# Will this change to a Trainium2 kernel pass its check?

The kernel runs 3 model parts in a row (switch, bloom560, glmedge) on the 8 cores of one Trainium2 chip. It is written with Tile and Bass and kept as a source tree under src/, which a build step joins into one file. The check builds it, runs it in the instruction-level simulator with the race detector on, and compares the outputs with a reference. The source before the change passes.

## The change

~~~diff
--- a/src/common/exchange.py
+++ b/src/common/exchange.py
@@ -2,32 +2,38 @@
 from concourse.replica_groups import get_cc_xor_peer_info
 from src.common.arena import BF
 from src.common.kernel import CORES
-def exchange(k, parts, **pattern):
-    sent = k.nc.gpsimd.remote_dma_broadcast_local_sem_inc * len(parts)
-    with k.tc.collective(replica_groups=CORES, shared_outs=[out for out, _ in parts], sems=len(parts) + 1) as cc:
+def exchange(k, parts, then=None, moves=(), **pattern):
+    n, sent = len(parts), k.nc.gpsimd.remote_dma_broadcast_local_sem_inc * len(parts)
+    outs = [out for out, _ in parts] + [every for _, every, _ in moves]
+    with k.tc.collective(replica_groups=CORES, shared_outs=outs, sems=n + 1 + len(moves)) as cc:
         for (out, in_), sem in zip(parts, cc.sems):
-            inc = cc.remote_dma_broadcast_einops(out, in_, remote_sem=sem, local_sem=cc.sems[-1], **pattern)
+            inc = cc.remote_dma_broadcast_einops(out, in_, remote_sem=sem, local_sem=cc.sems[n], **pattern)
             cc.wait_inc(sem, inc, acquire=[out])
-        cc.wait_inc(cc.sems[-1], sent, acquire_for_writing=[in_ for _, in_ in parts], block_collective=True)
+        cc.wait_inc(cc.sems[n], sent, acquire_for_writing=[in_ for _, in_ in parts], block_collective=True)
+        if then:
+            then()
+            send_to_rank0(k, cc, moves, cc.sems[n + 1 :])
 def on_rank0(k, work):
     for arm in k.tc.SwitchCoreId([mybir.EngineType.SP], n=128):
         if arm.logical % 8 == 0:
             work()
 def to_rank0(k, moves):
-    tc = k.tc
-    with tc.collective(replica_groups=CORES, shared_outs=[every for _, every, _ in moves], sems=len(moves), stream=moves[0][0].tensor.name) as cc:
-        for arm in tc.SwitchCoreId([mybir.EngineType.Pool], n=128):
-            rank = arm.logical % 8
-            if rank:
-                peer = get_cc_xor_peer_info(arm.logical, rank, node_id_4=arm.node_id_4)
-                route = dict(pid=peer.peer_pid, routing_id=peer.peer_routing_id, dma_engine_mask=peer.peer_dma_mask)
-                for (part, _, place), sem in zip(moves, cc.sems):
-                    cc.remote_dma(place(rank), part, remote_sem=sem, **route)
-                continue
+    with k.tc.collective(replica_groups=CORES, shared_outs=[every for _, every, _ in moves], sems=len(moves), stream=moves[0][0].tensor.name) as cc:
+        send_to_rank0(k, cc, moves, cc.sems, barrier=True)
+def send_to_rank0(k, cc, moves, sems, barrier=False):
+    for arm in k.tc.SwitchCoreId([mybir.EngineType.Pool], n=128):
+        rank = arm.logical % 8
+        if rank:
+            peer = get_cc_xor_peer_info(arm.logical, rank, node_id_4=arm.node_id_4)
+            route = dict(pid=peer.peer_pid, routing_id=peer.peer_routing_id, dma_engine_mask=peer.peer_dma_mask)
+            for (part, _, place), sem in zip(moves, sems):
+                cc.remote_dma(place(rank), part, remote_sem=sem, **route)
+            continue
+        if barrier:
             cc.wait_entry_barrier(synchronizes=[])
-            masks = [get_cc_xor_peer_info(arm.logical ^ r, r, node_id_4=arm.node_id_4).peer_dma_mask for r in range(1, 8)]
-            for (_, every, _), sem in zip(moves, cc.sems):
-                cc.wait_inc(sem, sum(mask.bit_count() for mask in masks), acquire=[every])
+        masks = [get_cc_xor_peer_info(arm.logical ^ r, r, node_id_4=arm.node_id_4).peer_dma_mask for r in range(1, 8)]
+        for (_, every, _), sem in zip(moves, sems):
+            cc.wait_inc(sem, sum(mask.bit_count() for mask in masks), acquire=[every])
 class Rows:
     def __init__(self, k, tile, out):
         self.k, self.tile = k, tile
@@ -47,9 +53,9 @@
     def own(self):
         for tile, _, cols in self.tiles:
             self.k.nc.scalar.dma_start(out=self.out[0:16, cols], in_=tile[0:16, :])
-    def send(self):
+    def moves(self):
         place = lambda every: lambda rank: every[16 * rank : 16 * rank + 16, :]
-        to_rank0(self.k, [(tile[0:16, :], every[:, :], place(every)) for tile, every, _ in self.tiles])
+        return [(tile[0:16, :], every[:, :], place(every)) for tile, every, _ in self.tiles]
     def store(self):
         for _, every, cols in self.tiles:
             self.k.nc.sync.dma_start(out=self.out[16:, cols], in_=every[16:, :])
--- a/src/common/stream.py
+++ b/src/common/stream.py
@@ -1,4 +1,4 @@
-RING = 16
+RING = 8
 class Stream:
     def __init__(self, tc):
         self.queue = tc.nc.sync
--- a/src/glmedge/front.py
+++ b/src/glmedge/front.py
@@ -17,17 +17,18 @@
     one = dve(v.tensor_copy(a.y1b[:, lo:mid], a.ps[:, lo:mid]))
     finished(k, dve, "y1b")
     dve.wait(v, one)
-    first = dve(mean_square(nc, v, a.junk3[:], a.y1b[:, lo:mid], R, a.r3[:, 0:1]))
+    dve.wait(v, dve(mean_square(nc, v, a.junk3[:], a.y1b[:, lo:mid], R, a.r3[:, 0:1])))
+    first = dve(v.tensor_scalar(a.r3[:, 0:1], a.r3[:, 0:1], EPS, None, op0=ALU.add))
     beside()
-    dve.wait(v, first)
     pe.wait(s, done[1])
-    act.wait(v, act(mean_square(nc, s, a.gate3[:, 0:512], a.ps[:, mid:hi], R, a.r3[:, 1:2])))
-    total = dve(v.tensor_scalar(a.r3[:, 0:1], a.r3[:, 0:1], a.r3[:, 1:2], EPS, op0=ALU.add, op1=ALU.add))
+    squared = act(mean_square(nc, s, a.gate3[:, 0:512], a.ps[:, mid:hi], R, a.r3[:, 1:2]))
+    act.wait(v, squared)
     two = dve(v.tensor_copy(a.y1b[:, mid:hi], a.ps[:, mid:hi]))
     finished(k, dve, "y1b")
-    dve.wait(s, total)
-    act.wait(s, act(s.activation(a.r3[:, 0:1], a.r3[:, 0:1], ACTF.Ln)))
-    rstd = act(s.activation(a.r3[:, 0:1], a.r3[:, 0:1], ACTF.Exp, scale=-0.5))
+    act.wait(s, squared)
+    dve.wait(s, first)
+    act.wait(s, act(s.activation(a.r3[:, 1:2], a.r3[:, 1:2], ACTF.Ln, bias=a.r3[:, 0:1])))
+    rstd = act(s.activation(a.r3[:, 0:1], a.r3[:, 1:2], ACTF.Exp, scale=-0.5))
     dve.wait(v, two)
     return rstd
 def scale(k, rstd):
--- a/src/schedule.py
+++ b/src/schedule.py
@@ -30,9 +30,7 @@
         y1.send()
         glm.feed(k)
         on_rank0(k, lambda: (y1.own(), y1.store()))
-        exchange(k, [(a.parts3_0[:], a.part3_0[:]), (a.parts3_1[:], a.part3_1[:])], rearrange="R (S j) f -> S (R j) f", sizes=dict(j=16))
-        glm.finish(k)
-        y2.own()
-        y2.send()
+        parts = [(a.parts3_0[:], a.part3_0[:]), (a.parts3_1[:], a.part3_1[:])]
+        exchange(k, parts, lambda: (glm.finish(k), y2.own()), y2.moves(), rearrange="R (S j) f -> S (R j) f", sizes=dict(j=16))
         on_rank0(k, y2.store)
 
--- a/src/switch/outproj.py
+++ b/src/switch/outproj.py
@@ -21,10 +21,13 @@
     for i, (lo, hi) in enumerate(WIDE):
         pe.wait(s, ticks[i])
         squared = act(mean_square(nc, s, a.junk_s[:, lo:hi], a.ps[:, lo:hi], D, a.rr[:, i : i + 1]))
-    act.wait(v, squared)
-    dve.wait(s, dve(v.tensor_scalar(a.rr[:, 0:1], a.rr[:, 0:1], a.rr[:, 1:2], EPS, op0=ALU.add, op1=ALU.add)))
-    act.wait(s, act(s.activation(a.rr[:, 0:1], a.rr[:, 0:1], ACTF.Ln)))
-    rstd = act(s.activation(a.rr[:, 0:1], a.rr[:, 0:1], ACTF.Exp, scale=-0.5))
+        if i == 0:
+            act.wait(v, squared)
+            first = dve(v.tensor_scalar(a.rr[:, 0:1], a.rr[:, 0:1], EPS, None, op0=ALU.add))
+    act.wait(s, squared)
+    dve.wait(s, first)
+    act.wait(s, act(s.activation(a.rr[:, 1:2], a.rr[:, 1:2], ACTF.Ln, bias=a.rr[:, 0:1])))
+    rstd = act(s.activation(a.rr[:, 0:1], a.rr[:, 1:2], ACTF.Exp, scale=-0.5))
     warm(k, 6, 6)
     act.wait(v, rstd)
     act.wait(s, rstd)
@@ -37,5 +40,4 @@
             rows = a.ps[:, 1024 * (h + 1) + lo : 1024 * (h + 1) + hi]
             pe.wait(eng, pe(nc.tensor.matmul(rows, a.sel[:, h, :], a.h1[:, lo:hi], start=True, stop=True)))
             c(copy(a.sent[:, h, lo:hi], rows))
-    warm(k, 6, 9)
 
--- a/src/switch/route.py
+++ b/src/switch/route.py
@@ -9,6 +9,7 @@
     st.load(a.gown, a.gown[:], src(g, k.pid_sp * 256, (2048, 4), (8, 32), (1, 8)))
 def masks(k):
     nc, a, v, dve, ps = k.nc, k.a, k.nc.vector, k.dve, k.a.bank(7)
+    warm(k, 6, 1)
     v.tensor_copy(a.gownf[:], a.gown[:])
     v.tensor_scalar(a.mall[:], a.gall[:], 0.0, None, op0=ALU.not_equal)
     dve.wait(v, dve(v.tensor_scalar(a.counti[:, 1:2], a.counti[:, 0:1], 2, 7, op0=ALU.logical_shift_right, op1=ALU.bitwise_and)))
@@ -18,7 +19,6 @@
     v.tensor_copy(a.mine[:, 0:1], a.sums[:, bass.ds(k.pid, 1)])
     dve.wait(v, dve(v.tensor_scalar(a.owner[:], a.count[:, 0:8].unsqueeze(2).broadcast_to([128, 8, 16]), a.core[:], None, op0=ALU.is_equal)))
     dve.wait(nc.tensor, dve(v.tensor_tensor(a.split[:], a.owner[:, :, 0:8], a.sums[:].unsqueeze(1).broadcast_to([128, 8, 8]), op=ALU.mult)))
-    warm(k, 6, 2)
     nc.tensor.matmul(ps[:, 0:8], a.below[:], a.mown[:], start=True, stop=True)
     nc.tensor.matmul(ps[:, 16:17], a.owner[:].rearrange("p d j -> p (d j)"), a.mine[:, 0:1], start=True, stop=True)
     k.pe.wait(v, k.pe(nc.tensor.matmul(ps[0:1, 64:128], a.ones[:, 0:1], a.split[:].rearrange("p r c -> p (r c)"), start=True, stop=True)))
--- a/src/switch/sections.py
+++ b/src/switch/sections.py
@@ -109,15 +109,16 @@
         outproj.begin(k)
         touch(k, pe="wo1", act="sent", dve="h1", bank=6, spare=5)
         warm(k, 6, 2)
-        ticks = outproj.project(k)
-        outproj.select(k, ticks)
+        constants.build_rows(k)
+        route.gated(k)
+        k.dve(k.nc.vector.tensor_copy(a.gm1f[:], a.gm1[:]))
+        ready = route.receiver(k)
+        outproj.select(k, outproj.project(k))
         finished(k, k.act, "sent")
         finished(k, k.dve, "sent")
         resume(k)
-        constants.build_rows(k)
-        route.gated(k)
-        k.dve(k.nc.vector.tensor_copy(a.gm1f[:], a.gm1[:]))
-        route.turn(k, route.receiver(k))
+        route.turn(k, ready)
+        warm(k, 6, 8)
 def expert(k):
     nc, a = k.nc, k.a
     with section(
@@ -127,8 +128,8 @@
         dve="ps gm1f hc relu1 hid1 eo back alibi2 slope2 ga2 gx2 gm2 bm2 ga2f gx2f gm2f bm2f wqkv2 wext2",
         pool="hid1 alibi2",
     ):
-        touch(k, pe="compact", act="hc relu1", dve="hid1")
-        warm(k, 5, 5)
+        touch(k, pe="compact", act="hc relu1", dve="hid1", spare=5)
+        warm(k, 6, 5)
         tail = k.pool(nc.gpsimd.memset(a.hid1[:, :, experts.SLOTS :], 0.0))
         got_down = load.load_expert(k, "down")
         bloom_load.load_out_projection(k, (1,))
~~~

## Review

The hunks in src/switch/sections.py move build_rows, route.gated and route.receiver ahead of outproj.select, move the touch spare, and change warm banks. Which touch and warm calls, with which banks, surround the moved calls?

~~~text
$ cat -n src/switch/sections.py | sed -n '84,163p'
84	        k.dve.wait(nc.vector, sides)
85	        own = qkv.own(k, 0, queries)
86	        first_v = qkv.project_v(k, 0, x, range(2, 4))
87	        keys.append(qkv.keys(k, 1, second_k, on_act=True))
88	        first_v = qkv.values(k, 0, first_v, ones)
89	        for ticket in got_b:
90	            nc.vector.wait_ge(*ticket)
91	        k.pool.wait(nc.vector, zeros)
92	        k.pool.wait(nc.scalar, zeros)
93	        k.pool.wait(nc.tensor, late)
94	        attention.Attention(k, x, ones, {0: [*keys, (k.dve, own)], 1: [(k.act, first_v)]}).run()
95	def dispatch(k):
96	    a = k.a
97	    with section(
98	        k, "switch_dispatch",
99	        pe="ps ident selg compact xo got1 wo1 sel h1 zeros below mown owner mine ones split blocks nrowb",
100	        act="ps zeros junk_s rr h1",
101	        dve="ps gown gownf mown rank sel pos16 selg gall mall sums mine core owner split nrow nrowb cnt ncmax row16 same16 counti gm1 gm1f val compact count comb expand h1 rr",
102	    ):
103	        rest(k, "mix1")
104	        bloom_load.load_up(k, (1,))
105	        bloom_load.load_out_projection(k, (0,))
106	        route.masks(k)
107	        route.sender(k)
108	        finished(k, k.dve, "flag")
109	        outproj.begin(k)
110	        touch(k, pe="wo1", act="sent", dve="h1", bank=6, spare=5)
111	        warm(k, 6, 2)
112	        ticks = outproj.project(k)
113	        outproj.select(k, ticks)
114	        finished(k, k.act, "sent")
115	        finished(k, k.dve, "sent")
116	        resume(k)
117	        constants.build_rows(k)
118	        route.gated(k)
119	        k.dve(k.nc.vector.tensor_copy(a.gm1f[:], a.gm1[:]))
120	        route.turn(k, route.receiver(k))
121	def expert(k):
122	    nc, a = k.nc, k.a
123	    with section(
124	        k, "switch_experts",
125	        pe="ps sent_in compact hc w_e_gate w_e_up hid1 w_e_down expand eo zeros",
126	        act="ps zeros gm1f hc relu1 eo back wraw2 ga2f wqkv2",
127	        dve="ps gm1f hc relu1 hid1 eo back alibi2 slope2 ga2 gx2 gm2 bm2 ga2f gx2f gm2f bm2f wqkv2 wext2",
128	        pool="hid1 alibi2",
129	    ):
130	        touch(k, pe="compact", act="hc relu1", dve="hid1")
131	        warm(k, 5, 5)
132	        tail = k.pool(nc.gpsimd.memset(a.hid1[:, :, experts.SLOTS :], 0.0))
133	        got_down = load.load_expert(k, "down")
134	        bloom_load.load_out_projection(k, (1,))
135	        bloom_load.load_up(k, (3, 4, 5, 6))
136	        ready = experts.compaction(k)
137	        aside = prepare.alongside(k)
138	        hid = experts.gate_up(k, ready, aside)
139	        for _ in aside:
140	            pass
141	        experts.expand(k, hid, experts.down(k, hid, tail, got_down))
~~~

The lines show dispatch touching bank 6 with spare 5, and expert calling touch with no bank or spare argument and warm on bank 5; the change gives that touch spare=5 and moves that warm to bank 6. Where are touch and warm defined, and which bank and count arguments do the warm calls pass?

~~~text
$ grep -rnE 'def (touch|warm|finished|resume|rest|section|receiver|turn|gated|build_rows|begin|project|select|compaction|mean_square)\b|warm\(k|RING|spare' src
src/bloom560/sections.py:11:def begin(k):
src/bloom560/sections.py:33:        warm(k, 3, 14)
src/bloom560/sections.py:53:        warm(k, 2, 4)
src/bloom560/sections.py:72:        warm(k, 3, 10)
src/bloom560/front.py:7:    warm(k, 4, 8)
src/bloom560/outproj.py:8:def begin(k):
src/bloom560/outproj.py:14:def project(k):
src/bloom560/outproj.py:24:    warm(k, 3, 8)
src/bloom560/attention.py:22:    def turn(self, u, *only):
src/bloom560/qkv.py:9:    def project(self, m, steps=range(KIN), free=()):
src/bloom560/qkv.py:33:    def turn(self):
src/switch/experts.py:4:def compaction(k):
src/switch/sections.py:22:        warm(k, 3, 10)
src/switch/sections.py:110:        touch(k, pe="wo1", act="sent", dve="h1", bank=6, spare=5)
src/switch/sections.py:111:        warm(k, 6, 2)
src/switch/sections.py:131:        warm(k, 5, 5)
src/switch/route.py:21:    warm(k, 6, 2)
src/switch/route.py:27:    warm(k, 6, 3)
src/switch/route.py:44:def gated(k):
src/switch/route.py:50:def receiver(k):
src/switch/route.py:69:def turn(k, ready):
src/switch/front.py:35:    def turn(self, j):
src/switch/outproj.py:7:def begin(k):
src/switch/outproj.py:10:def project(k):
src/switch/outproj.py:18:def select(k, ticks):
src/switch/outproj.py:28:    warm(k, 6, 6)
src/switch/outproj.py:40:    warm(k, 6, 9)
src/switch/attention.py:27:    def turn(self, u, *only):
src/switch/qkv.py:15:def project(k, m, n, tokens):
src/common/norm.py:6:def mean_square(nc, engine, junk, x, n, out):
src/common/warm.py:2:def warm(k, bank, n):
src/common/warm.py:6:def touch(k, pe="", act="", dve="", bank=7, spare=6):
src/common/warm.py:11:        cells = [column(name) for name in names.split()] + [k.a.bank(spare)[row : row + 1, 0:1]]
src/common/stream.py:1:RING = 16
src/common/stream.py:5:        self.ring = [tc.alloc_semaphore(f"load{i}") for i in range(RING)]
src/common/stream.py:6:        self.next, self.counts, self.done = 0, [0] * RING, {}
src/common/stream.py:8:        self.counts, self.done = [0] * RING, {}
src/common/stream.py:11:        self.next = (i + 1) % RING
src/common/stream.py:22:def rest(k, name):
src/common/stream.py:24:def resume(k):
(52 lines in all)
~~~

The list answers that in part: touch and warm lie in src/common/warm.py, and route.py warms bank 6 at lines 21 and 27. Which cells of which bank do touch and warm write, on which engines, and what waits tie the engines together there?

~~~text
$ cat -n src/common/warm.py | sed -n '1,40p'
1	from src.common.kernel import ACTF
2	def warm(k, bank, n):
3	    out = k.a.bank(bank) if isinstance(bank, int) else bank
4	    for _ in range(n):
5	        k.nc.tensor.matmul(out, k.a.zeros[:, 0:128], k.a.zeros[:], start=True, stop=True)
6	def touch(k, pe="", act="", dve="", bank=7, spare=6):
7	    nc, column = k.nc, k.a.first_column
8	    for name in pe.split():
9	        nc.tensor.matmul(k.a.bank(bank)[0:1, 0:1], column(name), k.a.zeros[:, 0:1], start=True, stop=True)
10	    for names, eng, c, row in ((act, nc.scalar, k.act, 0), (dve, nc.vector, k.dve, 32)):
11	        cells = [column(name) for name in names.split()] + [k.a.bank(spare)[row : row + 1, 0:1]]
12	        for cell in cells:
13	            rows = slice(0, 128) if cell.shape[0] == 128 else slice(row, row + 1)
14	            last = eng.activation(cell, k.a.zeros[rows, 0:1], ACTF.Copy) if eng is nc.scalar else eng.memset(cell, 0.0)
15	        c.wait(eng, c(last))
16	    return k.dve.n
~~~

The same list gave route.py's gated, receiver and turn; the sections.py hunk moves the calls of gated and receiver ahead of outproj.select. Which banks, tiles and waits do these functions use, and what does receiver return for turn?

~~~text
$ cat -n src/switch/route.py | sed -n '1,80p'
1	import concourse.bass as bass
2	from src.common.arena import BF
3	from src.common.kernel import ALU, AX, src
4	from src.common.warm import warm
5	from src.switch.config import SLOTS, WINDOW
6	def load_gates(k):
7	    g, st, a = k.ins["switch_gates"], k.stream, k.a
8	    st.load(a.gall, a.gall[:], g[:, :].rearrange("(p i) c -> p i c", i=8))
9	    st.load(a.gown, a.gown[:], src(g, k.pid_sp * 256, (2048, 4), (8, 32), (1, 8)))
10	def masks(k):
11	    nc, a, v, dve, ps = k.nc, k.a, k.nc.vector, k.dve, k.a.bank(7)
12	    v.tensor_copy(a.gownf[:], a.gown[:])
13	    v.tensor_scalar(a.mall[:], a.gall[:], 0.0, None, op0=ALU.not_equal)
14	    dve.wait(v, dve(v.tensor_scalar(a.counti[:, 1:2], a.counti[:, 0:1], 2, 7, op0=ALU.logical_shift_right, op1=ALU.bitwise_and)))
15	    v.tensor_copy(a.core[:], a.counti[:, 1:2])
16	    v.tensor_scalar(a.mown[:], a.gown[:], 0.0, None, op0=ALU.not_equal)
17	    dve.wait(v, dve(v.tensor_reduce(a.sums[:], a.mall[:].rearrange("p i c -> p c i"), axis=AX.X, op=ALU.add)))
18	    v.tensor_copy(a.mine[:, 0:1], a.sums[:, bass.ds(k.pid, 1)])
19	    dve.wait(v, dve(v.tensor_scalar(a.owner[:], a.count[:, 0:8].unsqueeze(2).broadcast_to([128, 8, 16]), a.core[:], None, op0=ALU.is_equal)))
20	    dve.wait(nc.tensor, dve(v.tensor_tensor(a.split[:], a.owner[:, :, 0:8], a.sums[:].unsqueeze(1).broadcast_to([128, 8, 8]), op=ALU.mult)))
21	    warm(k, 6, 2)
22	    nc.tensor.matmul(ps[:, 0:8], a.below[:], a.mown[:], start=True, stop=True)
23	    nc.tensor.matmul(ps[:, 16:17], a.owner[:].rearrange("p d j -> p (d j)"), a.mine[:, 0:1], start=True, stop=True)
24	    k.pe.wait(v, k.pe(nc.tensor.matmul(ps[0:1, 64:128], a.ones[:, 0:1], a.split[:].rearrange("p r c -> p (r c)"), start=True, stop=True)))
25	def sender(k):
26	    nc, a, v, dve, pe, ps = k.nc, k.a, k.nc.vector, k.dve, k.pe, k.a.bank(7)
27	    warm(k, 6, 3)
28	    dve(v.tensor_copy(a.nrowb[:, 0:1], ps[:, 16:17]))
29	    v.tensor_copy(a.nrow[:, 0:1], ps[:, 16:17])
30	    v.tensor_copy(a.cnt[0:1, :], ps[0:1, 64:128])
31	    ranks = dve(v.scalar_tensor_tensor(a.rank[:], ps[:, 0:8], 1.0, a.mown[:], op0=ALU.add, op1=ALU.mult))
32	    dve.wait(nc.tensor, ranks)
33	    before = pe(nc.tensor.matmul(ps[:, 17:18], a.blocks[:], a.nrowb[:, 0:1], start=True, stop=True))
34	    dve.wait(v, ranks)
35	    dve.wait(v, dve(v.tensor_scalar(a.rank[:], a.rank[:], -1.0, None, op0=ALU.add)))
36	    wide = lambda x: x.unsqueeze(2).broadcast_to([128, 8, 16])
37	    for h in range(2):
38	        sel, pos = a.sel[:, h, :].rearrange("p (c j) -> p c j", c=8), a.pos16[:, h, :].unsqueeze(1).broadcast_to([128, 8, 16])
39	        last = v.tensor_tensor(sel, wide(a.rank[:]), pos, op=ALU.is_equal)
40	    dve(last)
41	    pe.wait(v, before)
42	    v.tensor_copy(a.nrow[:, 1:2], ps[:, 17:18])
43	    overflow(k)
44	def gated(k):
45	    a, v = k.a, k.nc.vector
46	    for h in range(2):
47	        sel, selg = (x[:, h, :].rearrange("p (c j) -> p c j", c=8) for x in (a.sel, a.selg))
48	        last = v.tensor_tensor(selg, sel, a.gown[:].unsqueeze(2).broadcast_to([128, 8, 16]), op=ALU.mult)
49	    return k.dve(last)
50	def receiver(k):
51	    a, v, dve = k.a, k.nc.vector, k.dve
52	    dve.wait(v, dve.n)
53	    v.tensor_scalar(a.val[:, 0, :], a.row16[:], a.nrow[:, 0:1], None, op0=ALU.is_lt)
54	    dve.wait(v, dve(v.tensor_scalar(a.val[:, 1, :], a.row16[:], a.nrow[:, 1:2], 1.0, op0=ALU.add, op1=ALU.add)))
55	    dve.wait(v, dve(v.tensor_tensor(a.val[:, 0, :], a.val[:, 0, :], a.val[:, 1, :], op=ALU.mult)))
56	    dve.wait(v, dve(v.tensor_scalar(a.val[:, 0, :], a.val[:, 0, :], -1.0, None, op0=ALU.add)))
57	    v.tensor_scalar(a.compact[:, 0, :], a.count[:], a.val[:, 0, 0:1], None, op0=ALU.is_equal)
58	    return dve(v.tensor_scalar(a.compact[:, 1, :], a.count[:], a.val[:, 0, 1:2], None, op0=ALU.is_equal))
59	def overflow(k):
60	    a, v, dve = k.a, k.nc.vector, k.dve
61	    one = lambda i: a.ncmax[0:1, i : i + 1]
62	    v.tensor_reduce(one(9), a.cnt[0:1, :], axis=AX.X, op=ALU.max)
63	    dve.wait(v, dve(v.tensor_reduce(a.ncmax[0:1, 0:8], a.cnt[0:1, :].rearrange("p (r c) -> p c r", c=8), axis=AX.X, op=ALU.add)))
64	    dve.wait(v, dve(v.tensor_reduce(one(8), a.ncmax[0:1, 0:8], axis=AX.X, op=ALU.max)))
65	    dve.wait(v, dve(v.tensor_scalar(one(8), one(8), float(SLOTS), None, op0=ALU.is_gt)))
66	    dve.wait(v, dve(v.tensor_scalar(one(9), one(9), float(WINDOW), None, op0=ALU.is_gt)))
67	    dve.wait(v, dve(v.tensor_tensor(one(10), one(8), one(9), op=ALU.max)))
68	    dve(v.tensor_copy(a.flag[0:1, 0:1], one(10)))
69	def turn(k, ready):
70	    nc, a, v = k.nc, k.a, k.nc.vector
71	    bank = a.bank(7, dtype=BF)
72	    k.dve.wait(nc.tensor, ready)
73	    for h in range(2):
74	        nc.tensor.transpose(bank[:, 128 * h : 128 * h + 128], a.selg[:, h, :], a.ident[:])
75	        for s in range(2):
76	            last = nc.tensor.transpose(bank[:, 256 + 256 * s + 128 * h : 384 + 256 * s + 128 * h], a.compact[:, h, 128 * s : 128 * s + 128], a.ident[:])
77	    k.pe.wait(v, k.pe(last))
78	    v.tensor_copy(a.comb[:].rearrange("p h t -> p (h t)"), bank[:, 0:256])
79	    k.dve(v.tensor_copy(a.expand[:].rearrange("p s h t -> p (s h t)"), bank[:, 256:768]))
~~~

warm.py shows warm writes a full bank by matmul from zeros, and touch writes row 0 of the spare bank on scalar and row 32 on vector. route.py shows turn writing bank 7, and receiver waiting for a bare dve.n. Which columns of ps do outproj.project and select write and read, and with which waits?

~~~text
$ cat -n src/switch/outproj.py | sed -n '1,45p'
1	from src.common.arena import BF
2	from src.common.kernel import ACTF, ALU
3	from src.common.norm import mean_square
4	from src.common.warm import warm
5	from src.switch.config import D, EPS
6	WIDE = ((0, 512), (512, 768))
7	def begin(k):
8	    for lo, hi in WIDE:
9	        k.nc.tensor.matmul(k.a.ps[:, lo:hi], k.a.ident[:], k.a.xo[:, lo:hi], start=True, stop=False)
10	def project(k):
11	    nc, a = k.nc, k.a
12	    ticks = []
13	    for lo, hi in WIDE:
14	        for r in range(8):
15	            last = nc.tensor.matmul(a.ps[:, lo:hi], a.got1[:, r, :], a.wo1[:, r, lo:hi], start=False, stop=r == 7)
16	        ticks.append(k.pe(last))
17	    return ticks
18	def select(k, ticks):
19	    nc, a, pe, act, dve = k.nc, k.a, k.pe, k.act, k.dve
20	    v, s = nc.vector, nc.scalar
21	    for i, (lo, hi) in enumerate(WIDE):
22	        pe.wait(s, ticks[i])
23	        squared = act(mean_square(nc, s, a.junk_s[:, lo:hi], a.ps[:, lo:hi], D, a.rr[:, i : i + 1]))
24	    act.wait(v, squared)
25	    dve.wait(s, dve(v.tensor_scalar(a.rr[:, 0:1], a.rr[:, 0:1], a.rr[:, 1:2], EPS, op0=ALU.add, op1=ALU.add)))
26	    act.wait(s, act(s.activation(a.rr[:, 0:1], a.rr[:, 0:1], ACTF.Ln)))
27	    rstd = act(s.activation(a.rr[:, 0:1], a.rr[:, 0:1], ACTF.Exp, scale=-0.5))
28	    warm(k, 6, 6)
29	    act.wait(v, rstd)
30	    act.wait(s, rstd)
31	    wide = dve(v.tensor_scalar_mul(a.h1[:, 0:512], a.ps[:, 0:512], a.rr[:, 0:1]))
32	    act.wait(nc.tensor, act(s.activation(a.h1[:, 512:D], a.ps[:, 512:D], ACTF.Copy, scale=a.rr[:, 0:1])))
33	    for lo, hi in WIDE[::-1]:
34	        if lo == 0:
35	            dve.wait(nc.tensor, wide)
36	        for h, eng, c, copy in ((1, v, dve, v.tensor_copy), (0, s, act, s.copy)):
37	            rows = a.ps[:, 1024 * (h + 1) + lo : 1024 * (h + 1) + hi]
38	            pe.wait(eng, pe(nc.tensor.matmul(rows, a.sel[:, h, :], a.h1[:, lo:hi], start=True, stop=True)))
39	            c(copy(a.sent[:, h, lo:hi], rows))
40	    warm(k, 6, 9)
~~~

The outproj hunk also adds a wait on first and a bias read from rr. Where are section, finished, the counters class and the bank helper defined, so that the order of engines between sections can be read?

~~~text
$ grep -rnE 'def (section|finished|bank|wait|first_column|__call__|load|wait_for)\b|^class |_rust|contextmanager|import .*(section|finished)' src/common
src/common/arena.py:14:class Arena:
src/common/arena.py:26:    def first_column(self, name):
src/common/arena.py:31:    def bank(self, b, n=1, dtype=F32):
src/common/stream.py:2:class Stream:
src/common/stream.py:9:    def load(self, tensor, out, in_):
src/common/order.py:1:from contextlib import contextmanager
src/common/order.py:2:class Counter:
src/common/order.py:6:    def __call__(self, ins, by=1):
src/common/order.py:10:    def wait(self, engine, tick):
src/common/order.py:16:def finished(k, counter, *names):
src/common/order.py:18:@contextmanager
src/common/order.py:19:def section(k, name, **uses):
src/common/exchange.py:31:class Rows:
src/common/exchange.py:44:class Blocks:
src/common/softmax.py:14:class Units:
src/common/softmax.py:19:    def wait(self, engine, *key):
src/common/kernel.py:7:class Kernel:
~~~

The earlier list gave experts.py:4 as the place of compaction, which follows the touch and warm that now use banks 5 and 6. Which banks does compaction write, who reads them, and does anything order scalar and vector reads or writes against those matmuls?

~~~text
$ cat -n src/switch/experts.py | sed -n '1,60p'
1	from src.common.kernel import ACTF, ALU, chain
2	from src.switch.config import FT, KT, SLOTS
3	from src.switch.outproj import WIDE
4	def compaction(k):
5	    nc, a, pe = k.nc, k.a, k.pe
6	    ticks = []
7	    for bank, tiles in ((2, (0, 1)), (3, (2, 3)), (4, (4,)), (7, (5,))):
8	        outs = {t: a.bank(bank)[:, 256 * (t % 2) : 256 * (t % 2) + SLOTS] for t in tiles}
9	        for t in tiles:
10	            last = chain(nc, outs[t], ((a.sent_in[:, h, t::KT], a.compact[:, h, 0:SLOTS]) for h in range(2)))
11	        on_act = bank in (2, 4)
12	        eng, c = (nc.scalar, k.act) if on_act else (nc.vector, k.dve)
13	        pe.wait(eng, pe(last))
14	        for t in tiles:
15	            scale = a.gm1f[:, t : t + 1]
16	            ins = nc.scalar.activation(a.hc[:, t, :], outs[t], ACTF.Copy, scale=scale) if on_act else nc.vector.tensor_scalar_mul(a.hc[:, t, :], outs[t], scale)
17	            ticks.append((c, c(ins)))
18	    return ticks
19	def gate_up(k, ready, aside):
20	    nc, a, pe, dve, v, s = k.nc, k.a, k.pe, k.dve, k.nc.vector, k.nc.scalar
21	    ticks = []
22	    def arriving():
23	        for t, (c, tick) in enumerate(ready):
24	            c.wait(nc.tensor, tick)
25	            yield a.w_e_gate[:, t, 0::FT], a.hc[:, t, :]
26	    for m in range(FT):
27	        out, cols = a.bank((5, 6, 4, 7)[m % 4]), slice(m, None, FT)
28	        if m >= 4:
29	            dve.wait(nc.tensor, ticks[m - 4])
30	        if m:
31	            chain(nc, out[:, 0:SLOTS], ((a.w_e_gate[:, t, cols], a.hc[:, t, :]) for t in range(KT)))
32	        else:
33	            for t, (w, x) in enumerate(arriving()):
34	                nc.tensor.matmul(out[:, 0:SLOTS], w, x, start=t == 0, stop=t == KT - 1)
35	        tick = pe(chain(nc, out[:, 256 : 256 + SLOTS], ((a.w_e_up[:, t, cols], a.hc[:, t, :]) for t in range(KT))))
36	        pe.wait(s, tick)
37	        if m >= 2:
38	            dve.wait(s, ticks[m - 2])
39	        k.act.wait(v, k.act(s.activation(a.relu1[:, m % 2, :], out[:, 0:SLOTS], ACTF.Relu)))
40	        ticks.append(dve(v.tensor_tensor(a.hid1[:, m, 0:SLOTS], a.relu1[:, m % 2, :], out[:, 256 : 256 + SLOTS], op=ALU.mult)))
41	        next(aside, None)
42	    return ticks
43	def down(k, hid, zeros, got):
44	    nc, a, pe = k.nc, k.a, k.pe
45	    k.pool.wait(nc.tensor, zeros)
46	    done = []
47	    for (lo, hi), low, high in zip(WIDE, (2, 3), (4, 7)):
48	        first, second = a.bank(low)[:, 0 : hi - lo], a.bank(high)[:, 0 : hi - lo]
49	        for m in range(FT):
50	            k.dve.wait(nc.tensor, hid[m])
51	            if lo == 0 and m % 4 == 0:
52	                nc.tensor.wait_ge(*got[m // 4])
53	            last = nc.tensor.matmul(first, a.hid1[:, m, 0:128], a.w_e_down[:, m, lo:hi], start=m == 0, stop=m == FT - 1)
54	        pe.wait(nc.scalar, pe(last))
55	        done.append((k.act, k.act(nc.scalar.copy(a.eo[:, 0, lo:hi], first))))
56	        for m in range(FT):
57	            part = second[64 * (m % 2) : 64 * (m % 2) + 64, :]
58	            last = nc.tensor.matmul(part, a.hid1[:, m, 128:192], a.w_e_down[:, m, lo:hi], start=m < 2, stop=m >= FT - 2)
59	        pe.wait(nc.vector, pe(last))
60	        done.append((k.dve, k.dve(nc.vector.tensor_copy(a.eo[:, 1, lo:hi], second))))
~~~

experts.py shows gate_up opening in bank 5 at line 27, its own code waiting before the first matmul for the tick of column 0, counted by k.act, while touch with spare=5 now has vector write row 32 of bank 5. Does section in src/common/order.py order PE after that vector write, or tie the engines any other way?

~~~text
$ cat -n src/common/order.py | sed -n '1,50p'
1	from contextlib import contextmanager
2	class Counter:
3	    def __init__(self, tc, name, engine):
4	        self.sem, self.engine, self.n = tc.alloc_semaphore(name), engine, 0
5	        self.seen = {}
6	    def __call__(self, ins, by=1):
7	        ins.then_inc(self.sem, by)
8	        self.n += by
9	        return self.n
10	    def wait(self, engine, tick):
11	        if tick > self.seen.get(engine, 0):
12	            engine.wait_ge(self.sem, tick)
13	            self.seen[engine] = tick
14	    def reset(self):
15	        self.n, self.seen = 0, {}
16	def finished(k, counter, *names):
17	    k.early.setdefault((counter.sem, counter.n), []).extend(getattr(k.a, x)[:] for x in names)
18	@contextmanager
19	def section(k, name, **uses):
20	    counters = dict(pe=k.pe, act=k.act, dve=k.dve, pool=k.pool)
21	    for c in counters.values():
22	        c.reset()
23	    k.stream.reset()
24	    k.early, done = {}, {}
25	    with k.tc.tile_critical(name=name, done=done):
26	        yield
27	        for which, names in uses.items():
28	            c = counters[which]
29	            assert c.n, (name, which)
30	            done.setdefault((c.sem, c.n), []).extend(getattr(k.a, x)[:] for x in names.split())
31	        for key, tensors in (*k.early.items(), *k.stream.done.items()):
32	            done.setdefault(key, []).extend(tensors)
~~~

section resets the counters and opens tile_critical, so order.py adds no tie of its own between PE and the vector write of touch; Tile may add some. The expert lines call prepare, load and bloom_load before gate_up. Which lines in src/switch/prepare.py make tensor or scalar wait on a vector or pool tick, and is alongside a generator?

~~~text
$ grep -rnE 'def |yield|wait\((k\.)?(nc\.tensor|nc\.scalar|s|t|eng)\b|tensor\.wait_ge|scalar\.wait_ge' src/switch/prepare.py
grep: src/switch/prepare.py: No such file or directory
~~~

order.py leaves the ordering inside a section to explicit waits, if tile_critical adds none; that name stands at its line 25. Where do the docs describe tile_critical and the race detector, and does tile_critical synchronise accesses of different engines within it?

~~~text
$ grep -rnE 'tile_critical|[Rr]ace detector|race_detect|happens.before|vector clock' docs
(library or docs, not printed)
~~~

The path src/switch/prepare.py held no file, so alongside stays unread; the docs page on PSUM points at line 206 to checking by bank and quadrant, and the Tile page at line 118 says that Tile puts no waits between the instructions of a critical body. Where are alongside, load_expert and load_up, and which lines make tensor or scalar wait on vector or pool?

~~~text
$ grep -rnE 'def (alongside|load_expert|load_up|load_out_projection)\b|import.*\b(prepare|load)\b|(dve|pool)\.wait\((k\.)?(nc\.(tensor|scalar)|s|t|pe|eng|engine)\b' src
src/bloom560/sections.py:1:from src.bloom560 import attention, front, load, mlp, outproj, prepare
src/bloom560/sections.py:8:from src.glmedge import load as glm_load
src/bloom560/front.py:13:    dve.wait(s, two)
src/bloom560/front.py:19:    dve.wait(s, dve(v.bn_aggr(out=a.mv2[:], in_=a.st2[:, 0:4, :])))
src/bloom560/front.py:23:    dve.wait(nc.tensor, dve(v.tensor_scalar(a.z2[:], a.y0b[:], a.mv2[:, 0:1], a.mv2[:, 1:2], op0=ALU.subtract, op1=ALU.mult)))
src/bloom560/outproj.py:29:    dve.wait(s, dve(v.bn_aggr(out=a.mv2[:], in_=a.st2[:, 0:2, :])))
src/bloom560/outproj.py:35:    dve.wait(s, shift)
src/bloom560/outproj.py:37:    dve.wait(nc.tensor, first)
src/bloom560/attention.py:39:    k.dve.wait(k.nc.scalar, biases)
src/bloom560/prepare.py:16:def alongside(k):
src/bloom560/prepare.py:32:    dve.wait(s, cast)
src/bloom560/prepare.py:47:    dve.wait(nc.tensor, cols)
src/bloom560/load.py:21:def load_out_projection(k, halves):
src/bloom560/load.py:25:def load_up(k, chunks):
src/switch/experts.py:29:            dve.wait(nc.tensor, ticks[m - 4])
src/switch/experts.py:38:            dve.wait(s, ticks[m - 2])
src/switch/experts.py:45:    k.pool.wait(nc.tensor, zeros)
src/switch/experts.py:50:            k.dve.wait(nc.tensor, hid[m])
src/switch/experts.py:64:    dve.wait(nc.tensor, hid[FT - 1])
src/switch/sections.py:1:from src.bloom560 import load as bloom_load
src/switch/sections.py:2:from src.bloom560 import prepare
src/switch/sections.py:8:from src.switch import attention, experts, front, load, outproj, qkv, route
src/switch/sections.py:21:        k.pool.wait(nc.tensor, first)
src/switch/sections.py:37:        k.dve.wait(nc.scalar, gain)
src/switch/sections.py:92:        k.pool.wait(nc.scalar, zeros)
src/switch/sections.py:93:        k.pool.wait(nc.tensor, late)
src/switch/route.py:20:    dve.wait(nc.tensor, dve(v.tensor_tensor(a.split[:], a.owner[:, :, 0:8], a.sums[:].unsqueeze(1).broadcast_to([128, 8, 8]), op=ALU.mult)))
src/switch/route.py:32:    dve.wait(nc.tensor, ranks)
src/switch/route.py:72:    k.dve.wait(nc.tensor, ready)
src/switch/outproj.py:25:    dve.wait(s, dve(v.tensor_scalar(a.rr[:, 0:1], a.rr[:, 0:1], a.rr[:, 1:2], EPS, op0=ALU.add, op1=ALU.add)))
src/switch/outproj.py:35:            dve.wait(nc.tensor, wide)
src/switch/load.py:10:def load_out_projection(k):
src/switch/load.py:17:def load_expert(k, name):
src/switch/qkv.py:49:    k.pool.wait(s, ones)
src/glmedge/mlp.py:14:        k.dve.wait(s, self.gain)
src/glmedge/mlp.py:44:                k.dve.wait(nc.tensor, touched)
src/glmedge/mlp.py:67:            k.dve.wait(nc.tensor, hid[m // 4])
src/glmedge/front.py:28:    dve.wait(s, total)
~~~

The list puts alongside at src/bloom560/prepare.py:16, and in the same file a scalar wait on vector at line 32 and a tensor wait at line 47. gate_up calls next(aside) at line 41 only after its first bank. Is alongside a generator, or does it run those waits at once, before the first matmul into bank 5?

~~~text
$ cat -n src/bloom560/prepare.py | sed -n '1,60p'
1	from src.bloom560.config import BIG, KIN
2	from src.common import columns
3	from src.common.arena import BF
4	from src.common.kernel import ACTF, ALU
5	def zero(k):
6	    a, g = k.a, k.nc.gpsimd
7	    for tile in (a.gx2, a.bx2):
8	        g.memset(tile[:], 0.0)
9	    return k.pool(g.memset(a.wext2[:, :, 4:6, :], 0.0))
10	def pad(k):
11	    a, v = k.a, k.nc.vector
12	    k.act.wait(v, k.act.n)
13	    v.memset(a.qa2[64:128, :], 0.0)
14	    v.memset(a.qb2[0:64, :], 0.0)
15	    k.dve(v.memset(a.v2[:, :, :, 64:65], 1.0))
16	def alongside(k):
17	    a, g, v, s, pool, dve, act = k.a, k.nc.gpsimd, k.nc.vector, k.nc.scalar, k.pool, k.dve, k.act
18	    ints = a.alibi2[:, 1, :].bitcast(a.counti.dtype)
19	    pool.wait(v, pool(g.iota(ints, pattern=[[1, 1024]], base=-896, channel_multiplier=-1)))
20	    dve.wait(v, dve(v.tensor_scalar_mul(a.alibi2[:, 0, :], ints, a.slope2[:, 0:1])))
21	    yield
22	    scaled = dve(v.tensor_scalar_mul(a.alibi2[:, 1, :], ints, a.slope2[:, 1:2]))
23	    yield
24	    dve.wait(g, scaled)
25	    for h in range(2):
26	        out = a.alibi2[:, h, :]
27	        last = g.affine_select(out=out, in_=out, pattern=[[-1, 1024]], compare_op=ALU.is_ge, fill=-BIG, base=896, channel_multiplier=1)
28	    pool(last)
29	    for f, b in ((a.ga2f, a.ga2), (a.gx2f, a.gx2), (a.gm2f, a.gm2)):
30	        v.tensor_copy(f[:], b[:])
31	    cast = dve(v.tensor_copy(a.bm2f[:], a.bm2[:]))
32	    dve.wait(s, cast)
33	    dve.wait(v, cast)
34	    scaled = None
35	    for t in range(KIN + 1):
36	        if scaled is not None:
37	            act.wait(v, scaled)
38	            out = a.wqkv2[0:43, t - 1, :, :]
39	            dve(v.scalar_tensor_tensor(out, a.wext2[0:43, :, t - 1, :], a.gx2f[0:43, t - 1 : t], out, op0=ALU.mult, op1=ALU.add))
40	        if t < KIN:
41	            scaled = act(s.activation(a.wqkv2[:, t, :, :], a.wraw2[:, :, t, :], ACTF.Copy, scale=a.ga2f[:, t : t + 1]))
42	        yield
43	def biases(k):
44	    nc, a, v, pe, dve = k.nc, k.a, k.nc.vector, k.pe, k.dve
45	    pe.wait(v, pe(columns.turn(k, a.bank(7))))
46	    cols = dve(v.tensor_copy(a.cols[:], a.bank(7).bitcast(BF)[:, 0 : columns.NT]))
47	    dve.wait(nc.tensor, cols)
48	    pad(k)
49	    for m in range(3):
50	        out = a.bank(7)[:, m : m + 1]
51	        for t in range(KIN):
52	            nc.tensor.matmul(out, a.wraw2[:, m, t, :], a.ba2[:, t : t + 1], start=t == 0, stop=False)
53	        for t in range(KIN):
54	            last = nc.tensor.matmul(out, a.wext2[0:43, m, t, :], a.bx2[0:43, t : t + 1], start=False, stop=t == KIN - 1)
55	    pe.wait(v, pe(last))
56	    dve.wait(v, cols)
57	    at = columns.AT["bloom560_b_q"]
58	    dve.wait(v, dve(v.tensor_tensor(a.bias2[:, 0:3], a.bank(7)[:, 0:3], a.cols[:, at : at + 3], op=ALU.add)))
59	    return dve(v.tensor_scalar(a.bias2[:, 3:4], a.bias2[:, 0:1], 0.125, None, op0=ALU.mult))
~~~

alongside is a generator: its line 32 wait runs only after line 41 of experts.py calls it, past the first bank, and line 47 belongs to biases. That leaves bank 5 of PSUM as the heaviest hazard. Tile's entry waits, RING = 8 and the merged collective stay open, since their lines were not read. Does the check report an unordered access in that bank?

## Verdict

1. The change sets spare=5 in the expert touch and moves its warm to bank 6. warm.py:10-14 makes scalar write row 0 and vector row 32 of the spare bank; line 15 makes each engine wait only for itself.
2. Before, the spare was bank 6. gate_up (experts.py:27) reaches bank 6 at m=1, after the tensor engine has waited at line 24 for each hc tick, including k.dve ticks from bank 3, which follow the vector touch.
3. Now bank 5 is the spare, and m=0 writes it. Before its t=0 matmul (lines 33-34), gate_up's own code waits for the k.act tick of column 0, since bank 2 is on_act (line 11). That orders scalar's cell, not vector's. The first k.dve wait comes at t=2.
4. No indirect tie was found: compaction waits on pe only, and alongside (prepare.py:16-42) is a generator first advanced after m=0. By the docs, Tile puts no waits between the instructions of a critical body, and PSUM is checked by bank and quadrant.
5. outproj: its first wait on vector (diff) orders the dispatch touch before bank 5 is written; the new bias read waits for squared and first.
6. The trailing warm on bank 6 follows the last counted tick; the new spare avoids bank 6 there.
7. Open: collective merge, RING = 8, entry waits, load_expert's body, glmedge front. These weigh less than step 3, likely a data race.

Forecast: data race.

## The check

~~~text
tile_stack_switch_bloom560_glmedge.py: 40 modules, 1762 lines
E   concourse.bass_interp.WorkerRaceCondition: Worker process crashed during simulation: 1 (exit code 1), 2 (exit code 1), 3 (exit code 1), 4 (exit code 1), 5 (exit code 1), 6 (exit code 1), 7 (exit code 1), 8 (exit code 1)
E   Worker 1 raised bass_rust.PsumBankConflict: PSUM bank conflict (core 0): PE WRITE(ps) and the earlier DVE WRITE(ps) both use PSUM bank 5, partitions 32-63, and nothing orders them: the earlier instruction is DVE instruction #118 and engine PE is only synchronized with DVE instructions through #116. Two engines may not access one 2048-byte PSUM bank within the same 32-partition quadrant at the same time, reads included and whether or not their bytes overlap (here partitions 32-32 on DVE and 0-127 on PE): the bank is one single-ported RAM per partition and the hardware does not arbitrate. On trn2 the NEFF runs to completion and NRT reports TRAINIUM_NC_ERROR_TYPE_PSUM_COLLISION (NRT_EXEC_COMPLETED_WITH_ERR, code 1004), a colliding read can return corrupted data and a colliding Activation or DVE write is mostly dropped; measured for every pairing of a PE write, an Activation read or write and a DVE read or write in one block, clean across quadrants and across banks. Order the two with a semaphore wait, or put them on different banks. (neuron-cc's scheduler fences such pairs, in a pas
E   Prior Instruction I-1286 : DVE Memset wait:S[DMAHOSTGEN0_88]>=16 out=[dt.float32@ps_set+133632:[[4096, 1], [1, 1]]] mode=Const constant=0  update:S[dve]++1 layer=timed_kernel
E   Current Instruction I-1325 :  PE Matmult wait:S[load2]>=48 out=[dt.float32@ps_set+2560:[[4096, 128], [1, 176]]] in=[dt.bfloat16@timed_kernel/hc_141_set:[[1056, 128], [1, 176]], dt.bfloat16@timed_kernel/w_e_gate_110_set:[[9216, 128], [12, 128]]] start_tensor_calc=True stop_tensor_calc=False tile_size=(128, 128) tile_position=(0, 0)  layer=timed_kernel
E   Prior WRITE AP: PhysicalAccessPattern(ap=[[4096, 1], [1, 1]], offset=133632, dtype=dt.float32, dynamic_ap_info=None, memref='ps', memsetref='ps_set', shape_register=None, bass_ap=None)
E   Current WRITE AP: PhysicalAccessPattern(ap=[[4096, 128], [1, 176]], offset=2560, dtype=dt.float32, dynamic_ap_info=None, memref='ps', memsetref='ps_set', shape_register=None, bass_ap=None)
E   Prior Instruction Traceback:
E     File "test_sim_stack_switch_bloom560_glmedge.py", line 1161, in test_tile_stack_switch_bloom560_glmedge
E       _rtest()
E     File "test_sim_stack_switch_bloom560_glmedge.py", line 867, in test_tile_stack_switch_bloom560_glmedge
E       _ret = tile_stack_switch_bloom560_glmedge_kernel(tc, ins, outs)
E     File "src/main.py:29, in tile_stack_switch_bloom560_glmedge_kernel
E       schedule__run(k)
E     File "src/schedule.py:17, in schedule__run
E       switch_sections__expert(k)
E     File "src/switch/sections.py:131, in switch_sections__expert
E       common_warm__touch(k, pe="compact", act="hc relu1", dve="hid1", spare=5)
E     File "src/common/warm.py:14, in common_warm__touch
E       last = eng.activation(cell, k.a.zeros[rows, 0:1], common_kernel__ACTF.Copy) if eng is nc.scalar else eng.memset(cell, 0.0)
E   Current Instruction Traceback:
E     File "test_sim_stack_switch_bloom560_glmedge.py", line 1161, in test_tile_stack_switch_bloom560_glmedge
E       _rtest()
E     File "test_sim_stack_switch_bloom560_glmedge.py", line 867, in test_tile_stack_switch_bloom560_glmedge
E       _ret = tile_stack_switch_bloom560_glmedge_kernel(tc, ins, outs)
E     File "src/main.py:29, in tile_stack_switch_bloom560_glmedge_kernel
E       schedule__run(k)
E     File "src/schedule.py:17, in schedule__run
E       switch_sections__expert(k)
E     File "src/switch/sections.py:139, in switch_sections__expert
E       hid = switch_experts__gate_up(k, ready, aside)
E     File "src/switch/experts.py:34, in switch_experts__gate_up
E       nc.tensor.matmul(out[:, 0:switch_config__SLOTS], w, x, start=t == 0, stop=t == switch_config__KT - 1)
E   (The other workers' errors are in this exception's `raised`, and on stderr.)
1 failed
~~~

## Finding the cause

The check answered yes: a PSUM bank conflict in bank 5, partitions 32-63, between the vector Memset of touch and the first gate_up matmul. warm.py:16 already returns the vector tick of touch. Does a tensor wait on that tick, placed between compaction and gate_up, remove the conflict and let the run reach the comparison?

The message names vector instruction #118, the Memset of touch (warm.py:14) on row 32 of PSUM bank 5, and the matmul of experts.py:34 that writes all 128 partitions of bank 5; PE is synchronized with vector only through #116. At m=0 gate_up uses bank 5, and the counter tick that it awaits before t=0 is the k.act tick of hc column 0, because compaction gives bank 2 to scalar; the one wait printed on the matmul is on load2. The k.dve tick that would cover the Memset is awaited at t=2, after the matmuls t=0 and t=1. The change set this off with spare=5 in the expert touch of sections.py; with the former spare, bank 6, the first matmul came at m=1, after the t=2 wait. The cure should be a tensor wait on the tick that touch returns.

~~~diff
--- a/src/switch/sections.py
+++ b/src/switch/sections.py
@@ -128,7 +128,7 @@
         dve="ps gm1f hc relu1 hid1 eo back alibi2 slope2 ga2 gx2 gm2 bm2 ga2f gx2f gm2f bm2f wqkv2 wext2",
         pool="hid1 alibi2",
     ):
-        touch(k, pe="compact", act="hc relu1", dve="hid1", spare=5)
+        touched = touch(k, pe="compact", act="hc relu1", dve="hid1", spare=5)
         warm(k, 6, 5)
         tail = k.pool(nc.gpsimd.memset(a.hid1[:, :, experts.SLOTS :], 0.0))
         got_down = load.load_expert(k, "down")
@@ -136,6 +136,7 @@
         bloom_load.load_up(k, (3, 4, 5, 6))
         ready = experts.compaction(k)
         aside = prepare.alongside(k)
+        k.dve.wait(nc.tensor, touched)
         hid = experts.gate_up(k, ready, aside)
         for _ in aside:
             pass
~~~

The bank 5 conflict should disappear, since the tensor engine then waits for the vector Memset before the first gate_up matmul. No new cycle is expected, because the Memset precedes compaction on vector and waits for no matmul of gate_up. The check likely passes; the merged collective and RING = 8 remain unread.

~~~text
tile_stack_switch_bloom560_glmedge.py: 40 modules, 1763 lines
Relative error of output 0 in the simulator: 4.139e-03
Relative error of output 1 in the simulator: 6.875e-03
Relative error of output 2 in the simulator: 7.987e-03
1 passed
~~~

The fix was run again with one part left out at a time (lines of the changed kernel):
- src/switch/sections.py:131: needed; without it: E   NameError: name 'touched' is not defined
- src/switch/sections.py:139: needed; without it: E   concourse.bass_interp.WorkerRaceCondition: Worker process crashed during simulation: 1 (exit code 1), 2 (exit code 1), 3 (exit code 1), 4 (exit code 1), 5 (exit code 1), 6 (exit code 1), 7 (exit c

## Why

The expert touch in src/switch/sections.py, now with spare=5, has vector write row 32 of PSUM bank 5 (src/common/warm.py:11-14). At m=0, gate_up writes all partitions of that bank on PE; the counter tick it awaits before its t=0 matmul (src/switch/experts.py:34) is the k.act tick of hc column 0, and its first k.dve tick comes at t=2. The check raised PsumBankConflict for that pair: the Memset is DVE instruction #118, and PE was synchronized with DVE only through #116. With a PE wait on the tick returned by touch, the check passed; without that line, it ended in WorkerRaceCondition, its printed text cut before any pair.

For the expert touch, the spare bank held where PE awaited a vector tick covering the touch write before gate_up wrote that bank, and failed where none came first.

Read before the verdict: src/switch/sections.py:84-163, src/common/warm.py:1-40, src/switch/route.py:1-80, src/switch/outproj.py:1-45, src/switch/experts.py:1-60, src/common/order.py:1-50, src/bloom560/prepare.py:1-60.
